# Will this change to a Trainium2 kernel pass its check?

The kernel runs 4 model parts in a row (aimv2, gmlpb, mamba370, rnnt) on the 8 cores of one Trainium2 chip. It is written with Tile and Bass and kept as a source tree under src/, which a build step joins into one file. The check builds it, runs it in the instruction-level simulator with the race detector on, and compares the outputs with a reference. The source before the change passes.

## The change

~~~diff
--- a/src/aimv2/attention.py
+++ b/src/aimv2/attention.py
@@ -102,7 +102,7 @@
         columns = vectors.turn(k, k.bank[1:3])
         lane, c = turned[2]
         lane.hold(nc.tensor, c)
-        warm(k, k.bank[3], 9)
+        warm(k, k.bank[3], 7)
         finished(k, "goff", *added[2:])
         finished(k, ["wsum", "wdiag", "prow"], (k.pe, counts[3]))
         finished(k, "wposT", *turned[2:])
--- a/src/aimv2/dense.py
+++ b/src/aimv2/dense.py
@@ -51,7 +51,7 @@
         counts = [first_sums(k, 0, bank, cols=cols, late=(gate_up.GROUPS[-1][0], ready[-1])) for bank, cols in pieces]
         sums = gate_up.later(k, 0, (k.bank[1], k.bank[2]))
         ready = dense_in.norm_in(k, [(lambda i=i, p=p: first_out(k, 0, *p, counts[i]), p[1]) for i, p in enumerate(pieces)], k.bank[4])
-        k.stream.issue("wout1")
+        k.stream.issue("down11")
         nc.scalar.preload_act_table_set(GELU)
         left = gate_up.later_out(k, 0, (k.bank[1], k.bank[2]), sums)
         k.io[0].hold(nc.tensor, rows)
--- a/src/aimv2/down.py
+++ b/src/aimv2/down.py
@@ -15,13 +15,10 @@
 def first_sums(k, *args, **kwargs):
     Feed(first_pieces(k, *args, **kwargs)).drain()
     return k.pe.n
-def first_part(k, bank):
-    finished(k, ["x1_0", "x1p"], (k.dve, k.dve(k.nc.vector.tensor_tensor(k["x1p"][:], bank[0:ABC, :], k["x1_0"][:, 512:1024], ALU.add))))
 def first_out(k, n, bank, cols=slice(0, 512), count=None):
     k.pe.hold(k.nc.vector, count)
     place = slice(512 * n + cols.start, 512 * n + cols.stop)
-    x = k["x1p"][:, cols] if n else k["x1_0"][:, place]
-    c = k.dve(k.nc.vector.tensor_tensor(k["y0_0"][:, place], bank[0:ABC, cols], x, ALU.add))
+    c = k.dve(k.nc.vector.tensor_tensor(k["y0_0"][:, place], bank[0:ABC, cols], k["x1_0"][:, place], ALU.add))
     finished(k, "y0_0", (k.dve, c))
     return c
 def rest_sums(k, bank, lo, hi):
--- a/src/aimv2/plan.py
+++ b/src/aimv2/plan.py
@@ -39,7 +39,6 @@
     "hid": (W + 32768, [128, 22, OWN], BF16),
     "sg0": (W + 39808, [128, 3, OWN], BF16),
     "sg1": (W + 40768, [128, 3, OWN], BF16),
-    "x1p": (W + 39808, [ABC, 512], F32),
     "dth": (W + 15488, [128, 5, D], BF16),
     "dpart": (W + 39808, [128, 5, D], F32),
     "xo_0": (W + 59136, [ABC, DIM], BF16),
--- a/src/common/outputs.py
+++ b/src/common/outputs.py
@@ -24,16 +24,15 @@
             k.nc.sync.dma_start(out=to, in_=fro)
 def gather_early(k, after):
     with k.tc.issue_after(after.ins):
-        return gather(k, ("y1_all", 768, 512, _tokens(k["y1"], ABC)))
-def store_early(k, y1):
+        return gather(k, ("y1_all", 768, 512, _tokens(k["y1"], ABC)), ("y0_all", 768, 1024, _tokens(k["y0_0"], ABC)))
+def store_early(k, y1, y0):
     mark = k.nc.dram_tensor("mark", [1, 16], BF16)
-    with k.tc.issue_after(k.nc.sync.dma_start(out=mark[:, :], in_=k["recv5_1"][0:1, 0, 0, 0:16]).ins):
+    with k.tc.issue_after(k.nc.sync.dma_start(out=mark[:, :], in_=k["recv5_1"][0:1, 0, 0:16]).ins):
         store(k, k.outs[1], y1[:])
+        store(k, k.outs[0][0:768, :], y0[:])
 def late(k, after):
     with k.tc.issue_after(after.ins):
-        y0, y2, rest, y3 = gather(k, ("y0_all", 768, 1024, _tokens(k["y0_0"], ABC)), ("y2_all", 512, 1024, _tokens(k["y2"], AB)),
-                                  ("y0_rest", 512, 1024, _last(k["y0_1"])), ("y3_all", 480, 512, _halves(k["y3"])))
-    store(k, k.outs[0][0:768, :], y0[:])
+        y2, rest, y3 = gather(k, ("y2_all", 512, 1024, _tokens(k["y2"], AB)), ("y0_rest", 512, 1024, _last(k["y0_1"])), ("y3_all", 480, 512, _halves(k["y3"])))
     store(k, k.outs[2], y2[:])
     store(k, k.outs[0][768:1280, :], rest[:])
     store(k, k.outs[3], y3[:], by=None)
--- a/src/common/vectors.py
+++ b/src/common/vectors.py
@@ -2,13 +2,13 @@
 from src.common.arena import CONST, RECV
 from src.common.dims import BF16, F32, SEQ
 from src.common.pe import flip, flip_out
-FIRST = {"gmlpb_g_a0": 0, "gmlpb_b_a0": 4, "mamba370_g_a": 8, "mamba370_g_o": 16, "taps": 18, "rnnt_g_m": 34, "rnnt_b_m": 38, "rnnt_b_mup": 42,
-         "rnnt_b_in": 58, "rnnt_b_o": 70, "aimv2_g_m": 74}
-ROWS = 82
+FIRST = {"gmlpb_g_a0": 0, "gmlpb_b_a0": 4, "mamba370_g_a": 8, "mamba370_g_o": 16, "taps": 32, "rnnt_g_m": 48, "rnnt_b_m": 52, "rnnt_b_mup": 56,
+         "rnnt_b_in": 72, "rnnt_b_o": 84, "aimv2_g_m": 88, "own_g_o": 96}
+ROWS = 98
 DT_BIAS, A_LOG, SKIP, B_S = slice(0, 4), slice(4, 8), slice(8, 10), slice(10, 202)
 PLAN = {
     "rows": (CONST + 3488, [ROWS, 128], BF16),
-    "cols": (CONST + 1280, [128, ROWS], F32),
+    "cols": (CONST + 768, [128, ROWS], F32),
     "urows": (CONST + 4032, [14, 128], BF16),
     "ucols": (CONST + 4384, [128, 14], F32),
     "brows": (RECV + 10240, [65, 202], BF16),
@@ -30,7 +30,9 @@
     for row, cols in ((0, slice(0, 128)), (32, slice(0, 64)), (64, slice(64, 128))):
         k.pool(nc.gpsimd.memset(k["blhs"][row:row + 1, cols], 1.0))
     for name, lo in FIRST.items():
-        if name != "taps":
+        if name == "own_g_o":
+            lane.dma(start(out=rows[lo:lo + 2, :], in_=ins["mamba370_g_o"][bass.ds(pid * 256, 256)].rearrange("(k p) -> k p", p=128)))
+        elif name != "taps":
             src = ins[name].rearrange("(k p) -> k p", p=128)
             lane.dma(start(out=rows[lo:lo + src.shape[0], :], in_=src))
     taps, lo = ins["mamba370_taps"], FIRST["taps"]
--- a/src/gmlpb/dense_out.py
+++ b/src/gmlpb/dense_out.py
@@ -1,5 +1,5 @@
 from src.aimv2 import gate_up
-from src.aimv2.down import first_part, first_pieces, release, rest_out, rest_sums
+from src.aimv2.down import first_out, release, rest_out, rest_sums
 from src.common.dims import ABC, ALU, LN_EXP
 from src.common.pe import Feed, warm
 from src.common.section import behind, finished, section
@@ -20,6 +20,9 @@
                 for i in range(2):
                     half = slice(64 * i, 64 * i + 64)
                     dve.hold(nc.tensor, dve(nc.vector.tensor_tensor(prod[half, tiles], k["recv3_1"][half].rearrange("p (j i) t -> p i j t", i=2)[:, i], u[half, tiles], ALU.mult)))
+            if g == 0:
+                dve.hold(nc.sync)
+                k.stream.issue("down12")
             for t in range(4 * g, 4 * g + 4):
                 mm = nc.tensor.matmul(k.bank[5][0:ABC, :], prod[:, t, :], k[f"wout{t // 6}"][:, t % 6, :], start=False, stop=t == 11)
         c = pe(mm)
@@ -30,19 +33,17 @@
         pe.hold(nc.vector, c)
         added = dve(nc.vector.tensor_tensor(y[:], k.bank[5][0:ABC, :], k["y0_0"][:, 0:512], ALU.add))
         finished(k, "y1", (dve, added))
-        first = Feed(first_pieces(k, 1, k.bank[7], 0, 16))
-        first.take(8)
+        k.first.take(8)
         sent = norm_in(k, added, k.bank[6])
         finished(k, "send4", (dve, sent))
         dve.hold(nc.tensor, multiplied)
         copied = turned(k, added, k.bank[1])
         finished(k, "y1T", (k.act, copied))
-        first.drain()
+        k.first.drain()
         summed = pe.n
         rest = Feed(rest_sums(k, k.bank[0], 0, 8))
         rest.drain()
-        pe.hold(nc.vector, summed)
-        first_part(k, k.bank[7])
+        first_out(k, 1, k.bank[7], count=summed)
         summed = pe.n
         release(k, 0)
         last = warm(k, k.bank[4], 1, 64)
--- a/src/gmlpb/plan.py
+++ b/src/gmlpb/plan.py
@@ -8,7 +8,7 @@
     "y1": (W + 15552, [ABC, DIM], BF16),
     "wposT": (W + 20480, [128, CORES, T], BF16),
     "goff": (W + 41728, [128, 2, T], F32),
-    "wsum": (CONST + 1632, [ABC, CORES], F32),
+    "wsum": (CONST + 4448, [ABC, CORES], F32),
     "wdiag": (W + 51200, [ABC + 1, CORES, ABC], BF16),
     "brow": (W + 47872, [128, HALF], BF16),
     "gxn": (W + 50976, [ABC, DIM], BF16),
--- a/src/gmlpb/spatial.py
+++ b/src/gmlpb/spatial.py
@@ -1,5 +1,7 @@
 from src.aimv2 import gate_up
+from src.aimv2.down import first_pieces
 from src.common.dims import ALU
+from src.common.pe import Feed
 from src.common.section import behind, finished, section
 from src.gmlpb.config import parts
 from src.mamba370.weights import tap_diagonals
@@ -17,7 +19,7 @@
                     if not started:
                         started = True
                         pe.hold(nc.sync, pe(mm))
-                        k.stream.issue("down10")
+                        k.stream.issue("wout1")
                 pe.hold(nc.vector, pe(mm))
                 out, off = (t.rearrange("p (c t) -> p c t", c=4) for t in (ps[:, 0:384], k["goff"][:, q, 384 * th:384 * th + 384]))
                 copied.append((k.dve, k.dve(nc.vector.scalar_tensor_tensor(k[f"send3_{q}"][:, 4 * th:4 * th + 4, :], out, k["ucols"][:, 12 + q:13 + q], off, ALU.mult, ALU.add))))
@@ -30,7 +32,8 @@
         tap_diagonals(k)
         k.dve.hold(nc.tensor, copied[1][1])
         sums = gate_up.later(k, 2, k.bank[0:2])
-        pe.hold(nc.sync, sums[0])
-        k.stream.issue("down11")
         gate_up.later_tanh(k, 2, k.bank[0], sums[0])
+        k.first = Feed(first_pieces(k, 1, k.bank[7]))
+        k.first.take(4)
+        finished(k, "bank7", (pe, sums[1]))
 
--- a/src/main.py
+++ b/src/main.py
@@ -18,8 +18,6 @@
         "mamba370_dt_bias": (EIGHT,),
         "mamba370_a_log": (EIGHT,),
         "mamba370_skip": (EIGHT,),
-        "mamba370_g_o": (EIGHT,),
-        "mamba370_w_o": (EIGHT, None),
         "rnnt_h0": (EIGHT, None),
     }
 def tile_stack_aimv2_gmlpb_mamba370_rnnt_kernel(tc, ins, outs):
--- a/src/mamba370/loads.py
+++ b/src/mamba370/loads.py
@@ -6,8 +6,10 @@
 def _pg(k):
     return [((ALL, ALL, slice(0, 256)), k.ins["mamba370_w_u"][:, 2048:2304].rearrange("(k p) n -> p k n", p=128)),
             ((ALL, ALL, slice(256, 260)), k.ins["mamba370_w_dt"].rearrange("(k p) n -> p k n", p=128))]
-def _out(k):
-    return [(ALL, k.ins["mamba370_w_o"].rearrange("(f p) n -> p f n", p=128))]
+def _out(h):
+    return lambda k: [(ALL, k.ins["mamba370_w_o"][1024 * h:1024 * h + 1024, 0:512].rearrange("(k p) n -> p k n", p=128))]
+def _own(k):
+    return [(ALL, k.ins["mamba370_w_o"][bass.ds(k.core * 256, 256), 512:1024].rearrange("(f p) n -> p f n", p=128))]
 W_IN = [("wzv", [128, 2, 8, 256], _zv), ("wpg", [128, 8, 260], _pg), ("wf", [128, 4, 772], None)]
-W_OUT = [("mwo", [128, 2, 1024], _out)]
+W_OUT = [*[(f"mwo{h}", [128, 8, 512], _out(h)) for h in range(2)], ("mwos", [128, 2, 512], _own)]
 
--- a/src/mamba370/mix.py
+++ b/src/mamba370/mix.py
@@ -45,9 +45,9 @@
         s.mark(f"R{h}", k.pe, last)
     def finish(self, f):
         k, s = self.k, self.s
-        gated = k[f"gated{f}"][:].rearrange("p c l -> p (c l)")
+        send = k[f"send5_{f}"][:].rearrange("p c l -> p (c l)")
         s.need(k.nc.vector, f"R{2 * f}", f"R{2 * f + 1}", f"Uz{f}")
-        for out, mix, gate in zip(cores(gated), time(self.acc[f][:]), cores(k["zs"][:, f, :])):
+        for out, mix, gate in zip(cores(send), time(self.acc[f][:]), cores(k["zs"][:, f, :])):
             last = k.nc.vector.tensor_tensor(out, mix, gate, ALU.mult)
         s.mark(f"F{f}", k.dve, last)
 
--- a/src/mamba370/own.py
+++ b/src/mamba370/own.py
@@ -1,7 +1,8 @@
-from src.common.dims import AB, ALU, BF16, CORES
+from src.common.dims import AB, ACT, ALU, BF16, CORES
 from src.common.pe import flip, flip_out, mm
 from src.common.norms import rstd
 from src.common.section import finished
+from src.common.vectors import column
 from src.mamba370.config import INNER
 def norm_in(k, ready, bank):
     nc, dve, act, y, st = k.nc, k.dve, k.act, k["y1"], k["mstats"]
@@ -17,14 +18,37 @@
     view, c = flip(k, bank, k["y1"][0:AB, :], AB, 4)
     k.pe.hold(k.nc.scalar, c)
     return k.act(k.nc.scalar.copy(k["y1T"][:], view))
-def scale(k, bank):
+def gains(k, tiles, engine, lane):
+    for t in tiles:
+        w, g = k[f"mwo{t // 8}"][:, t % 8], column(k, "mamba370_g_o", 16)[:, t:t + 1]
+        last = engine.activation(w, w, ACT.Copy, scale=g) if engine is k.nc.scalar else engine.tensor_scalar(w, w, g, None, ALU.mult)
+    return lane, lane(last)
+def squares(k):
+    nc, (m0, m1) = k.nc, (k[f"recv5_{f}"] for f in range(2))
+    first = k.act(nc.scalar.activation(k["sq"][:, 0], m0[:], ACT.Square))
+    return first, k.dve(nc.vector.tensor_tensor(k["sq"][:, 1], m1[:], m1[:], ALU.mult))
+def scale(k, squared, bank):
+    for f, lane in enumerate((k.act, k.dve)):
+        lane.hold(k.nc.tensor, squared[f])
+        for c in range(CORES):
+            last = mm(k, bank[:, 0:AB], k["ones"][:], k["sq"][:, f, c, :], f == c == 0, f == 1 and c == CORES - 1)
+    return rstd(k, k["mrs"][:], bank[:, 0:AB], [(k.pe, k.pe(last))], 1 / INNER)
+def w_out(k, bank):
+    out = _tiles(bank)
+    for f in range(2):
+        for c in range(CORES):
+            for t in range(4):
+                tile = 2 * c + f
+                last = mm(k, out[:, t], k[f"mwo{tile // 8}"][:, tile % 8, 128 * t:128 * t + 128], k[f"recv5_{f}"][:, c, :], f == c == t == 0, f == 1 and c == 7)
+        if f:
+            k.pe(last)
+        yield
+    for h in range(2):
+        k.stream.release(f"mwo{h}", k.pe, k.pe.n)
+def add_up(k, piece, bank):
+    out = _tiles(bank)[:, 2 * piece:2 * piece + 2]
     for c in range(CORES):
-        last = mm(k, bank[:, 0:AB], k["ones"][:], k["recv5_1"][:, c, 2, :], c == 0, c == CORES - 1)
-    return rstd(k, k["mrs"][:], bank[:, 0:AB], [(k.pe, k.pe(last))], 1 / INNER)
-def add_up(k, piece, bank):
-    out = _tiles(bank)[:, 2 * (piece % 2):2 * (piece % 2) + 2]
-    for c in range(CORES):
-        last = mm(k, out, k["ident"][:], k[f"recv5_{piece}"][:, c, 0:2, :], piece % 2 == c == 0, c == CORES - 1)
+        last = mm(k, out, k["ident"][:], k[f"recvb_{piece}"][:, c, :, :], piece == c == 0, c == CORES - 1)
     return k.pe(last)
 def _tiles(bank):
     return bank[:, 0:4 * AB].rearrange("p (t a) -> p t a", t=4)
--- a/src/mamba370/partial.py
+++ b/src/mamba370/partial.py
@@ -1,35 +1,26 @@
-from src.common.dims import ACT, ALU
+from src.common.dims import ALU
 from src.common.vectors import column
-PIECES = ((0, 1), (2, 3), (4, 5), (6, 7))
-BANKS = ((1, "Uz1"), (2, "Uz0"), (5, "X2"), (7, "vd"), (3, "F0"), (6, "X3"), (4, "F1"), (1, "O0"))
+BANKS = ((3, "F0"), (6, "X3"), (4, "F1"), (1, "Uz1"))
 class Partial:
     def __init__(self, k, s):
         self.k, self.s = k, s
     def gain(self):
         k, nc = self.k, self.k.nc
-        k.stream.ready(nc.vector, "mwo")
+        k.stream.ready(nc.vector, "mwos")
         for f in range(2):
-            last = nc.vector.tensor_scalar(k["mwo"][:, f], k["mwo"][:, f], column(k, "mamba370_g_o", 2)[:, f:f + 1], None, ALU.mult)
+            last = nc.vector.tensor_scalar(k["mwos"][:, f], k["mwos"][:, f], column(k, "own_g_o", 2)[:, f:f + 1], None, ALU.mult)
         self.s.mark("wo", k.dve, last)
-    def product(self, t, *features):
+    def product(self, t):
         k, s, nc = self.k, self.s, self.k.nc
         number, reader = BANKS[t]
         s.need(nc.tensor, "wo", reader)
-        for f in features:
+        for f in range(2):
             s.need(nc.tensor, f"F{f}")
-            last = nc.tensor.matmul(k.bank[number][:], k["mwo"][:, f, 128 * t:128 * t + 128], k[f"gated{f}"][:].rearrange("p c l -> p (c l)"), start=f == 0, stop=f == 1)
+            last = nc.tensor.matmul(k.bank[number][:], k["mwos"][:, f, 128 * t:128 * t + 128], k[f"send5_{f}"][:].rearrange("p c l -> p (c l)"), start=f == 0, stop=f == 1)
         s.mark(f"Y{t}", k.pe, last)
     def out(self, t, engine, lane):
         k, s = self.k, self.s
         s.need(engine, f"Y{t}")
         copy = engine.copy if engine is k.nc.scalar else engine.tensor_copy
-        s.mark(f"O{t}", lane, copy(k[f"send5_{t // 2}"][:, :, t % 2, :], k.bank[BANKS[t][0]][:].rearrange("p (c l) -> p c l", c=8)))
-    def square(self, f):
-        k, s = self.k, self.s
-        s.need(k.nc.scalar, f"F{f}", "L3")
-        s.mark(f"Q{f}", k.act, k.nc.scalar.activation(k[f"msq{f}"][:], k[f"gated{f}"][:], ACT.Square))
-    def squares(self):
-        k, s = self.k, self.s
-        s.need(k.nc.vector, "Q0", "Q1")
-        s.mark("Q", k.dve, k.nc.vector.tensor_tensor(k["send5_1"][:, :, 2, :], k["msq0"][:], k["msq1"][:], ALU.add))
+        s.mark(f"O{t}", lane, copy(k[f"sendb_{t // 2}"][:, :, t % 2, :], k.bank[BANKS[t][0]][:].rearrange("p (c l) -> p c l", c=8)))
 
--- a/src/mamba370/plan.py
+++ b/src/mamba370/plan.py
@@ -32,18 +32,15 @@
     "th1": (W + 1024, [128, T], BF16),
     "th2": (W + 2048, [128, T], BF16),
     "th3": (W + 3072, [128, T], BF16),
-    "gated0": (EXTRA + 6144, [128, CORES, AB], BF16),
-    "gated1": (EXTRA + 7168, [128, CORES, AB], BF16),
-    "msq0": (W + 30720, [128, CORES, AB], BF16),
-    "msq1": (W + 31744, [128, CORES, AB], BF16),
-    "send5_0": (W + 24576, [128, CORES, 2, AB], BF16),
-    "send5_1": (W + 26624, [128, CORES, 3, AB], BF16),
-    "send5_2": (W, [128, CORES, 2, AB], BF16),
-    "send5_3": (W + 2048, [128, CORES, 2, AB], BF16),
-    "recv5_0": (RECV, [128, CORES, 2, AB], BF16),
-    "recv5_1": (RECV + 2048, [128, CORES, 3, AB], BF16),
-    "recv5_2": (RECV + 5120, [128, CORES, 2, AB], BF16),
-    "recv5_3": (RECV + 12800, [128, CORES, 2, AB], BF16),
+    "send5_0": (EXTRA + 6144, [128, CORES, AB], BF16),
+    "send5_1": (EXTRA + 7168, [128, CORES, AB], BF16),
+    "recv5_0": (RECV + 12800, [128, CORES, AB], BF16),
+    "recv5_1": (RECV + 13824, [128, CORES, AB], BF16),
+    "sendb_0": (W, [128, CORES, 2, AB], BF16),
+    "sendb_1": (W + 2048, [128, CORES, 2, AB], BF16),
+    "recvb_0": (RECV, [128, CORES, 2, AB], BF16),
+    "recvb_1": (RECV + 2048, [128, CORES, 2, AB], BF16),
+    "sq": (W + 26624, [128, 2, CORES, AB], BF16),
     "y2": (W + 22528, [AB, DIM], BF16),
     "y1T": (W + 19712, [128, 4, AB], BF16),
     "mrs": (W + 6144, [128, AB], F32),
--- a/src/mamba370/sequence.py
+++ b/src/mamba370/sequence.py
@@ -1,10 +1,9 @@
-from src.aimv2.down import first_out, first_pieces
 from src.common.lanes import Steps
-from src.common.pe import Feed, warm
+from src.common.pe import warm
 from src.common.section import behind, finished, section
-from src.mamba370 import link, steps
+from src.mamba370 import link, own, steps
 from src.mamba370.mix import Mix
-from src.mamba370.partial import PIECES, Partial
+from src.mamba370.partial import Partial
 from src.mamba370.project import Project, in_order
 from src.rnnt.loads import biases
 EXP = "exp_and_others"
@@ -16,7 +15,7 @@
         p, mix, part = Project(k, s), Mix(k, s, bank[5:7]), Partial(k, s)
         in_order(k, s)
         s.need(nc.sync, "in4")
-        k.stream.issue("rup0")
+        k.stream.issue("rin1")
         rows = biases(k, k.io[0])
         p.dense("3", bank[1])
         steps.sizes(k, s, bank[7])
@@ -35,7 +34,6 @@
         p.evac("1", *act)
         p.conv("2", bank[3])
         steps.rows_out(k, s, bank[7])
-        part.gain()
         p.conv("3", bank[4])
         p.tanh("2")
         mix.spread(0)
@@ -83,39 +81,27 @@
         mix.join(2)
         mix.far(3)
         mix.product(2)
-        tail = Feed(first_pieces(k, 1, bank[0], 16))
-        s.need(nc.tensor, "behind")
-        tail.take(3)
         p.silu("z0")
         mix.finish(0)
-        part.square(0)
-        for t in range(4):
-            part.product(t, 0)
         mix.join(3)
         mix.product(3)
         mix.finish(1)
-        tail.drain()
-        summed = k.pe.n
-        part.square(1)
+        part.gain()
+        gained = [own.gains(k, tiles, *engine) for tiles, engine in ((range(0, 5), dve), (range(10, 14), act))]
         for t in range(4):
-            part.product(t, 1)
-        part.out(0, *dve)
-        part.out(1, *act)
-        part.squares()
-        part.out(2, *dve)
-        part.out(3, *act)
-        for t in range(4, 8):
-            part.product(t, 0, 1)
+            part.product(t)
             part.out(t, *(act if t % 2 else dve))
-        first_out(k, 1, bank[0], count=summed)
+        gained += [own.gains(k, tiles, *engine) for tiles, engine in ((range(5, 10), dve), (range(14, 16), act))]
+        for h in range(2):
+            finished(k, f"mwo{h}", *gained)
         finished(k, "pre", s.at["C0"])
         finished(k, "u", s.at["K1"])
         finished(k, [f"th{n}" for n in range(4)], s.at["Uz0"])
         finished(k, "bmd", (k.io[0], rows))
-        for i, tiles in enumerate(PIECES):
-            finished(k, f"send5_{i}", *[s.at[f"O{t}"] for t in tiles], *([s.at["Q"]] if i == 1 else []))
-        k.stream.release("mwo", *s.at["Y7"])
+        for f in range(2):
+            finished(k, f"send5_{f}", s.at[f"F{f}"])
+            finished(k, f"sendb_{f}", s.at[f"O{2 * f}"], s.at[f"O{2 * f + 1}"])
+        k.stream.release("mwos", *s.at["Y3"])
         behind(k)
-        s.need(nc.tensor, "O3")
         warm(k, k.bank[7], 1)
 
--- a/src/rnnt/last.py
+++ b/src/rnnt/last.py
@@ -4,7 +4,7 @@
 from src.common.section import behind, finished, section
 from src.mamba370 import own
 from src.rnnt import drive, loop, mlp
-LOADS = {2: "rdn0", 5: "rdn1"}
+LOADS = {0: "rup0", 2: "rup1", 4: "rdn0", 6: "rdn1"}
 def last(k):
     nc = k.nc
     with section(k, "last"):
@@ -13,14 +13,14 @@
         state = loop.first(k, k.bank[5])
         drive.biases(k, state)
         first_n = loop.early(k, state)
-        k.pe.hold(nc.sync, first_n)
-        k.stream.issue("rup1")
         padded = k.pool(nc.gpsimd.memset(k["trC"][:], 0.0))
-        own.add_up(k, 0, k.bank[2])
-        scale = own.scale(k, k.bank[3])
-        summed = own.add_up(k, 1, k.bank[2])
+        squared = own.squares(k)
+        product = Feed(own.w_out(k, k.bank[2]))
+        product.take()
+        scale = own.scale(k, squared, k.bank[3])
+        product.drain()
         nc.scalar.preload_act_table_set(SIGMOID)
-        ready = own.add(k, scale, k.bank[2], summed, "y2T0")
+        ready = own.add(k, scale, k.bank[2], k.pe.n, "y2T0")
         driven = drive.drive(k, ready)
         k.pool.hold(nc.vector, padded)
         at, rest = {}, Feed(rest_sums(k, k.bank[0], 8, 22))
@@ -31,7 +31,7 @@
             if i in (0, 4):
                 at["rows"] = own.rows(k, at.get("second", ready), k.bank[2], f"y2T{i // 4}")
             if i in (1, 2):
-                at["sums"] = own.add_up(k, i + 1, k.bank[3])
+                at["sums"] = own.add_up(k, i - 1, k.bank[3])
             if i:
                 rest.take(1)
             if i == 7:
--- a/src/schedule.py
+++ b/src/schedule.py
@@ -11,16 +11,17 @@
 from src.rnnt.last import last
 from src.rnnt import loads as rnnt_loads
 LOADS = [*gmlpb_loads.POSITION, *aimv2_loads.FIRST, mamba_loads.W_IN[0], gmlpb_loads.W_OUT[0], *mamba_loads.W_IN[1:], *aimv2_loads.DOWN[0],
-         *gmlpb_loads.W_IN, gmlpb_loads.W_OUT[1], *aimv2_loads.DOWN[1][:2], *mamba_loads.W_OUT, aimv2_loads.DOWN[1][2], *rnnt_loads.GATES[2:],
+         *gmlpb_loads.W_IN, *aimv2_loads.DOWN[1][:2], gmlpb_loads.W_OUT[1], aimv2_loads.DOWN[1][2], *mamba_loads.W_OUT, *rnnt_loads.GATES[2:],
          *rnnt_loads.GATES[:2], *rnnt_loads.DENSE]
 SLOT = [*range(14), 1,
         0, 14, 2, 3,
         4, 5, 6,
         7, 0, 2,
-        8, 9, 10,
-        13, 11,
-        2, 12, 7, 14,
-        1, 8, 0, 3, 9]
+        8, 9,
+        10, 11,
+        13, 12, 0,
+        2, 7, 1, 14,
+        10, 3, 4, 8, 0]
 def run(k):
     attention(k)
     turn = "R e S t -> S e R t"
@@ -34,11 +35,10 @@
     arrived = k.nc.gpsimd.tensor_copy(k["ghalf"][0:1, 0:1], k["recv4"][0:1, 0, 0, 0:1])
     early = outputs.gather_early(k, arrived)
     sequence(k)
-    part = lambda i: (k[f"recv5_{i}"][:], k[f"send5_{i}"][:], "R p S q l -> S p R q l")
-    exchange.send(k, part(0), part(1))
-    arrived = k.nc.gpsimd.tensor_copy(k["ghalf"][0:1, 1:2], k["recv5_1"][0:1, 0, 0, 0:1])
+    exchange.send(k, *[(k[f"recv5_{f}"][:], k[f"send5_{f}"][:], "R p S l -> S p R l") for f in range(2)])
+    arrived = k.nc.gpsimd.tensor_copy(k["ghalf"][0:1, 1:2], k["recv5_1"][0:1, 0, 0:1])
     with k.tc.issue_after(arrived.ins):
-        exchange.send(k, part(2), part(3))
+        exchange.send(k, *[(k[f"recvb_{i}"][:], k[f"sendb_{i}"][:], "R p S q l -> S p R q l") for i in range(2)])
     outputs.store_early(k, *early)
     last(k)
     outputs.late(k, arrived)
~~~

## Review

The diff changes the SLOT and LOADS lists of src/schedule.py and many stream.issue names. This read of src/schedule.py asks how LOADS and SLOT are paired.

~~~text
$ cat -n src/schedule.py | sed -n '1,50p'
1	from src.aimv2 import loads as aimv2_loads
2	from src.aimv2.attention import attention
3	from src.aimv2.dense import dense
4	from src.common import exchange, outputs
5	from src.common.dims import ABC
6	from src.gmlpb import loads as gmlpb_loads
7	from src.gmlpb.dense_out import dense_out
8	from src.gmlpb.spatial import spatial
9	from src.mamba370 import loads as mamba_loads
10	from src.mamba370.sequence import sequence
11	from src.rnnt.last import last
12	from src.rnnt import loads as rnnt_loads
13	LOADS = [*gmlpb_loads.POSITION, *aimv2_loads.FIRST, mamba_loads.W_IN[0], gmlpb_loads.W_OUT[0], *mamba_loads.W_IN[1:], *aimv2_loads.DOWN[0],
14	         *gmlpb_loads.W_IN, gmlpb_loads.W_OUT[1], *aimv2_loads.DOWN[1][:2], *mamba_loads.W_OUT, aimv2_loads.DOWN[1][2], *rnnt_loads.GATES[2:],
15	         *rnnt_loads.GATES[:2], *rnnt_loads.DENSE]
16	SLOT = [*range(14), 1,
17	        0, 14, 2, 3,
18	        4, 5, 6,
19	        7, 0, 2,
20	        8, 9, 10,
21	        13, 11,
22	        2, 12, 7, 14,
23	        1, 8, 0, 3, 9]
24	def run(k):
25	    attention(k)
26	    turn = "R e S t -> S e R t"
27	    exchange.send(k, (k["recv1a"][:], k["send1a"][:], turn), (k["recv1b"][:], k["send1b"][:], turn))
28	    dense(k)
29	    exchange.send(k, (k["recv2"][0:ABC], k["gvn"][:].rearrange("p (s f) -> p s f", s=8), "R t S f -> S t R f"))
30	    spatial(k)
31	    exchange.send(k, *[(k[f"recv3_{q}"][:], k[f"send3_{q}"][:], "R f S t -> S f R t") for q in range(2)])
32	    dense_out(k)
33	    exchange.send(k, (k["recv4"][:], k["send4"][:], "R p q l -> S p R q l"))
34	    arrived = k.nc.gpsimd.tensor_copy(k["ghalf"][0:1, 0:1], k["recv4"][0:1, 0, 0, 0:1])
35	    early = outputs.gather_early(k, arrived)
36	    sequence(k)
37	    part = lambda i: (k[f"recv5_{i}"][:], k[f"send5_{i}"][:], "R p S q l -> S p R q l")
38	    exchange.send(k, part(0), part(1))
39	    arrived = k.nc.gpsimd.tensor_copy(k["ghalf"][0:1, 1:2], k["recv5_1"][0:1, 0, 0, 0:1])
40	    with k.tc.issue_after(arrived.ins):
41	        exchange.send(k, part(2), part(3))
42	    outputs.store_early(k, *early)
43	    last(k)
44	    outputs.late(k, arrived)
~~~

LOADS is a flat list joined from sections' lists, SLOT gives a slot number for each; the pairing code is not in this file. This grep over src follows the stream name of the diff: which lines issue, release, or make ready each load, and where is the stream class?

~~~text
$ grep -rnE 'stream\.|SLOT|class Stream|LOADS|\.ready\(|^(DOWN|GATES|DENSE|W_IN|W_OUT|FIRST|POSITION) ?=|def release|release\(' src
src/main.py:27:    k.stream = Stream(k, schedule.LOADS, schedule.SLOT)
src/aimv2/down.py:10:        k.stream.ready(nc.tensor, f"down{n}{f // 8}")
src/aimv2/down.py:31:            k.stream.ready(nc.tensor, f"down{n}{f // 8}")
src/aimv2/down.py:37:def release(k, *pieces):
src/aimv2/down.py:40:            k.stream.release(f"down{n}{j}", k.pe, k.pe.n)
src/aimv2/project.py:12:            k.stream.ready(nc.tensor, f"wo{h // 4}")
src/aimv2/project.py:28:                k.stream.release(f"wo{j}", k.pe, c)
src/aimv2/dense.py:17:        k.stream.issue("wout0")
src/aimv2/dense.py:23:        k.stream.issue("wpg")
src/aimv2/dense.py:32:        k.stream.take(nc.vector)
src/aimv2/dense.py:40:                k.stream.issue(ISSUE[g])
src/aimv2/dense.py:54:        k.stream.issue("wout1")
src/aimv2/attention.py:43:        k.stream.issue("gate4")
src/aimv2/loads.py:10:FIRST = [(f"wo{j}", [128, 4, 1024], _cols("aimv2_w_o", 0, 1024, 512 * j, 512 * j + 512)) for j in range(2)]
src/aimv2/loads.py:14:DOWN = [[(f"down{n}{j}", [128, 8, 512], _down(n, j, cnt)) for j, cnt in enumerate((8, 8, 6))] for n in range(2)]
src/aimv2/gate_up.py:20:            k.stream.ready(k.nc.tensor, name)
src/aimv2/gate_up.py:28:                k.stream.release(f"{m}{f // 4}", k.pe, k.pe.n)
src/aimv2/gate_up.py:30:                k.stream.release("gu5", k.pe, k.pe.n)
src/schedule.py:13:LOADS = [*gmlpb_loads.POSITION, *aimv2_loads.FIRST, mamba_loads.W_IN[0], gmlpb_loads.W_OUT[0], *mamba_loads.W_IN[1:], *aimv2_loads.DOWN[0],
src/schedule.py:16:SLOT = [*range(14), 1,
src/common/section.py:6:    k.stream.restart()
src/common/arena.py:9:SLOT = 8 * KB
src/common/arena.py:10:SLOTS = 14
src/common/arena.py:11:EXTRA = RING + SLOT * SLOTS
src/common/stream.py:1:from src.common.arena import RING, SLOT, SLOTS
src/common/stream.py:4:class Stream:
src/common/stream.py:7:        self.lane = [Lane(k.tc, f"slot{s}") for s in range(SLOTS + 1)]
src/common/stream.py:24:        return self.k.place(name, RING + SLOT * s, shape)
src/common/stream.py:38:    def release(self, name, lane, count, last=True):
src/common/vectors.py:5:FIRST = {"gmlpb_g_a0": 0, "gmlpb_b_a0": 4, "mamba370_g_a": 8, "mamba370_g_o": 16, "taps": 18, "rnnt_g_m": 34, "rnnt_b_m": 38, "rnnt_b_mup": 42,
src/gmlpb/dense_in.py:28:        k.stream.ready(nc.tensor, name)
src/gmlpb/dense_in.py:53:            k.stream.ready(nc.tensor, *[name for name, *_ in pieces])
src/gmlpb/dense_in.py:61:        k.stream.release(f"win{j}", pe, pe.n)
src/gmlpb/dense_out.py:13:        k.stream.ready(nc.tensor, "wout0", "wout1")
src/gmlpb/dense_out.py:29:            k.stream.release(f"wout{h}", pe, c)
src/gmlpb/dense_out.py:47:        release(k, 0)
src/gmlpb/offset.py:6:    k.stream.ready(nc.scalar, name)
src/gmlpb/offset.py:18:        k.stream.release(f"wp{h}", k.pool, c)
src/gmlpb/loads.py:23:POSITION = [(f"wp{h}", [ABC, 4, T], _w_pos(h)) for h in range(2)]
src/gmlpb/loads.py:24:W_IN = [(f"win{j}", [128, 4, 1024], _w_in(j)) for j in (1, 2, 0)]
(68 lines in all)
~~~

The list shows Stream in src/common/stream.py line 4, built in src/main.py line 27, with issue calls in src/aimv2/dense.py and src/aimv2/attention.py; the list was cut at 40 of 68. This read asks how a load picks its slot, what it waits for, and what ready and release do.

~~~text
$ cat -n src/common/stream.py | sed -n '1,60p'
1	from src.common.arena import RING, SLOT, SLOTS
2	from src.common.lanes import Lane
3	from src.common.section import finished
4	class Stream:
5	    def __init__(self, k, loads, slots):
6	        self.k, self.loads, self.next = k, loads, 0
7	        self.lane = [Lane(k.tc, f"slot{s}") for s in range(SLOTS + 1)]
8	        self.slot = {load[0]: s for load, s in zip(loads, slots, strict=True)}
9	        self.holder, self.freed = {}, set()
10	        self.credit, self.arrival = {}, {}
11	        k.lanes += self.lane
12	        k.loose |= set(self.lane)
13	    def restart(self):
14	        self.credit, self.arrival = {}, {}
15	    def take(self, engine):
16	        name, shape, _ = self.loads[self.next]
17	        s = self.slot[name]
18	        old = self.holder.get(s)
19	        assert old is None or old in self.freed, f"{name} would overwrite {old}, which is still in use"
20	        for lane, count in self.credit.pop(s, ()):
21	            lane.hold(engine, count)
22	        self.holder[s] = name
23	        self.next += 1
24	        return self.k.place(name, RING + SLOT * s, shape)
25	    def issue(self, upto):
26	        k = self.k
27	        while upto not in self.holder.values() or self.holder[self.slot[upto]] != upto:
28	            name, _, parts = self.loads[self.next]
29	            t, lane = self.take(k.nc.sync), self.lane[self.slot[name]]
30	            for where, src in parts(k):
31	                lane.dma(k.nc.sync.dma_start(out=t[where], in_=src))
32	            self.arrival[name] = lane.n
33	            finished(k, name, (lane, lane.n))
34	    def ready(self, engine, *names):
35	        for name in names:
36	            if name in self.arrival:
37	                self.lane[self.slot[name]].hold(engine, self.arrival[name])
38	    def release(self, name, lane, count, last=True):
39	        s = self.slot[name]
40	        arrived = [(self.lane[s], self.arrival[name])] if name in self.arrival else []
41	        finished(self.k, name, *arrived, (lane, count))
42	        if last:
43	            self.credit[s] = ((lane, count),)
44	            self.freed.add(name)
~~~

The class answers: issue walks LOADS in order, take asserts that the slot's old holder is in freed and holds the released count on the engine it is given, nc.sync from issue, and place puts the tile at RING plus SLOT times the number. This grep over src/rnnt asks for the rnnt load list's shapes and the issue, release and ready calls of the rnnt part.

~~~text
$ grep -rnE 'stream\.(issue|release|ready)|^LOADS|LOADS\[|GATES|DENSE|ISSUE|\(f?"(rup|rin|rdn|rg)[^"]*", \[' src/rnnt
src/rnnt/drive.py:4:GATES = (("r", 0, 4), ("n", 2, 5), ("z", 1, 6))
src/rnnt/drive.py:9:    for _, gate, bank in GATES:
src/rnnt/drive.py:15:    k.stream.ready(nc.tensor, "rin0", "rin1")
src/rnnt/drive.py:18:    for name, gate, bank in GATES:
src/rnnt/drive.py:25:        k.stream.release(f"rin{h}", pe, pe.n)
src/rnnt/last.py:7:LOADS = {2: "rdn0", 5: "rdn1"}
src/rnnt/last.py:17:        k.stream.issue("rup1")
src/rnnt/last.py:30:                k.stream.issue(LOADS[i])
src/rnnt/loop.py:26:    k.stream.ready(k.nc.tensor, "rback0", "rback1")
src/rnnt/loop.py:60:        k.stream.release(f"rback{h}", pe, pe.n)
src/rnnt/mlp.py:15:    k.stream.ready(k.nc.tensor, "rwo")
src/rnnt/mlp.py:61:    k.stream.ready(nc.tensor, "rup0", "rup1", "rdn0", "rdn1")
src/rnnt/mlp.py:95:        k.stream.release(name, pe, c)
src/rnnt/loads.py:6:GATES = [(f"rin{h}", [128, 2, 3, 512], _gates("rnnt_w_in", h)) for h in range(2)]
src/rnnt/loads.py:7:GATES += [(f"rback{h}", [128, 2, 3, 512], _gates("rnnt_w_back", h)) for h in range(2)]
src/rnnt/loads.py:8:DENSE = [("rwo", [128, 4, 512], _plain("rnnt_w_o", 0, 512, 0, 512))]
src/rnnt/loads.py:9:DENSE += [(f"rup{h}", [128, 4, 1024], _plain("rnnt_w_mup", 1024 * h, 1024, 0, 512)) for h in range(2)]
src/rnnt/loads.py:10:DENSE += [(f"rdn{h}", [128, 8, 512], _plain("rnnt_w_mdown", 0, 512, 1024 * h, 1024 * h + 1024)) for h in range(2)]
~~~

The diff rewrites the release and issue order of the sequence section. This read of src/mamba370/sequence.py asks which steps precede the tail.

~~~text
$ cat -n src/mamba370/sequence.py | sed -n '10,89p'
10	EXP = "exp_and_others"
11	def sequence(k):
12	    nc, bank = k.nc, k.bank
13	    act, dve = (nc.scalar, k.act), (nc.vector, k.dve)
14	    with section(k, "mamba_sequence"):
15	        s = Steps(k)
16	        p, mix, part = Project(k, s), Mix(k, s, bank[5:7]), Partial(k, s)
17	        in_order(k, s)
18	        s.need(nc.sync, "in4")
19	        k.stream.issue("rup0")
20	        rows = biases(k, k.io[0])
21	        p.dense("3", bank[1])
22	        steps.sizes(k, s, bank[7])
23	        p.evac("3", *dve)
24	        p.dense("2", bank[2])
25	        steps.logs(k, s, bank[7])
26	        nc.scalar.preload_act_table_set(EXP)
27	        p.dense("0", bank[0])
28	        p.evac("2", *dve)
29	        steps.softplus(k, s)
30	        steps.run(k, s, bank[7])
31	        p.dense("1", bank[1], "E3")
32	        p.evac("0", *act)
33	        steps.parts(k, s, bank[7])
34	        steps.rows(k, s, bank[7])
35	        p.evac("1", *act)
36	        p.conv("2", bank[3])
37	        steps.rows_out(k, s, bank[7])
38	        part.gain()
39	        p.conv("3", bank[4])
40	        p.tanh("2")
41	        mix.spread(0)
42	        p.silu("2")
43	        mix.spread(1)
44	        p.tanh("3")
45	        mix.cut(0)
46	        p.conv("1", bank[3], "U2")
47	        p.silu("3")
48	        mix.near(0)
49	        mix.cut(1)
50	        p.conv("0", bank[4], "U3")
51	        p.tanh("1")
52	        mix.near(1)
53	        link.links(k, s, [bank[2], bank[0], bank[7]])
54	        p.silu("1")
55	        p.tanh("0")
56	        p.dense("z1", bank[1], "E1")
57	        link.diagonal(k, s)
58	        mix.far(0)
59	        p.silu("0")
60	        link.behind(k, s)
61	        mix.acc = bank[3:5]
62	        mix.spread(2)
63	        mix.skip(0, "U1")
64	        link.turn_values(k, s, bank[7], "behind")
65	        mix.far(1)
66	        mix.cut(2)
67	        mix.join(0)
68	        mix.spread(3)
69	        mix.skip(1, "U0")
70	        p.dense("z0", bank[2], "behind")
71	        k.stream.release("wf", k.pe, k.pe.n)
72	        p.tanh("z1")
73	        link.values(k, s, bank[7])
74	        mix.near(2)
75	        mix.product(0)
76	        mix.cut(3)
77	        mix.join(1)
78	        mix.far(2)
79	        mix.product(1)
80	        p.silu("z1")
81	        p.tanh("z0")
82	        mix.near(3)
83	        mix.join(2)
84	        mix.far(3)
85	        mix.product(2)
86	        tail = Feed(first_pieces(k, 1, bank[0], 16))
87	        s.need(nc.tensor, "behind")
88	        tail.take(3)
89	        p.silu("z0")
~~~

The rnnt loads are rin, rback (6144 bytes in each partition by shape) then rwo, rup and rdn; the sequence read showed one issue at line 19. The diff issues down11 in dense and wout1 early in spatial, into slots 9 and 10. This grep asks which gate and up tiles FIRST lists, and in which order, which with SLOT gives their slots.

~~~text
$ grep -rnE . src/aimv2/loads.py
1:import concourse.bass as bass
2:from src.common.dims import A, AB, ABC, B, C, D
3:ALL = slice(None)
4:def _cols(name, lo, n, k0=0, k1=1024):
5:    return lambda k: [(ALL, k.ins[name][k0:k1, lo:lo + n].rearrange("(k p) n -> p k n", p=128))]
6:def _two(lo, n):
7:    return lambda k: [((ALL, i), k.ins[f"aimv2_w_{m}"][:, lo:lo + n].rearrange("(k p) n -> p k n", p=128)) for i, m in enumerate(("gate", "up"))]
8:def _down(n, j, cnt):
9:    return lambda k: [((ALL, slice(0, cnt)), k.ins["aimv2_w_down"][1024 * j:1024 * j + 128 * cnt, 512 * n:512 * n + 512].rearrange("(k p) n -> p k n", p=128))]
10:FIRST = [(f"wo{j}", [128, 4, 1024], _cols("aimv2_w_o", 0, 1024, 512 * j, 512 * j + 512)) for j in range(2)]
11:for _j in range(5):
12:    FIRST += [(f"{m}{_j}", [128, 8, 512], _cols(f"aimv2_w_{m}", 512 * _j, 512)) for m in ("gate", "up")]
13:FIRST += [("gu5", [128, 2, 8, 256], _two(2560, 256))]
14:DOWN = [[(f"down{n}{j}", [128, 8, 512], _down(n, j, cnt)) for j, cnt in enumerate((8, 8, 6))] for n in range(2)]
15:def x_tile(k, i):
16:    k.io[i].dma(k.nc.sync.dma_start(out=k[f"xt{i}"][:], in_=k.ins["aimv2_x"][128 * i:128 * i + 128, :]))
17:def gain(k, lane):
18:    lane.dma(k.nc.sync.dma_start(out=k["garows"][:], in_=k.ins["aimv2_g_a"].rearrange("(p k) -> p k", k=8)))
19:def qkv_weight(k, n, lane):
20:    lane.dma(k.nc.sync.dma_start(out=k["wqkv"][:, "qkv".index(n)], in_=k.ins[f"aimv2_w_{n}"].rearrange("(p k) n -> p k n", k=8)))
21:def own_rows(k, lane, pid):
22:    nc, x, abc, d = k.nc, k.ins["aimv2_x"], k["xo_0"], k["xo_1"]
23:    lane.dma(nc.gpsimd.dma_start(out=abc[0:A, :], in_=x[0:480, :].rearrange("(i r) f -> i r f", i=10)[:, bass.ds(pid * 6, 6), :]))
24:    for out, lo, hi, n in ((abc[A:AB, :], 480, 512, B), (abc[AB:ABC, :], 512, 768, C)):
25:        lane.dma(nc.gpsimd.dma_start(out=out, in_=x[lo:hi, :][bass.ds(pid * n, n), :]))
26:    for n in range(2):
27:        lane.dma(nc.gpsimd.dma_start(out=d[D * n:D * n + D, :], in_=x[768:1280, 512 * n:512 * n + 512][bass.ds(pid * D, D), :]))
28:    return lane.n
~~~

For the holders of slots 8 to 12, the release line 28 of src/aimv2/gate_up.py was printed by the earlier grep. This read asks in which group each gate or up tile is released.

~~~text
$ cat -n src/aimv2/gate_up.py | sed -n '1,75p'
1	from src.common.dims import ABC, ACT, ALU, D, OWN
2	from src.common.lanes import Ring
3	AHEAD = [(0, 3), (3, 3)]
4	WHOLE = [(6, 2)]
5	PART = [(8, 5), (13, 5), (18, 4)]
6	GROUPS = AHEAD + WHOLE + PART
7	LATER = [(8, 4), (12, 5), (17, 5)]
8	FIRST, LAST, ALL = (0, ABC), (ABC, D), (0, OWN)
9	def _weight(k, which, f):
10	    if f < 20:
11	        name = f"{('gate', 'up')[which]}{f // 4}"
12	        return name, k[name][:, :, 128 * (f % 4):128 * (f % 4) + 128]
13	    return "gu5", k["gu5"][:, which, :, 128 * (f - 20):128 * (f - 20) + 128]
14	def _sums(k, pair, tiles, tokens, width, free=True):
15	    (f0, cnt), (t0, n) = tiles, tokens
16	    for f in range(f0, f0 + cnt):
17	        counts = []
18	        for which in range(2):
19	            name, w = _weight(k, which, f)
20	            k.stream.ready(k.nc.tensor, name)
21	            at = width * (f - f0) + (t0 if width == OWN else 0)
22	            for kt in range(8):
23	                last = k.nc.tensor.matmul(pair[which][:, at:at + n], w[:, kt, :], k["h2T"][:, kt, t0:t0 + n], start=kt == 0, stop=kt == 7)
24	            if f == f0 + cnt - 1 or f % 4 == 3:
25	                counts.append(k.pe(last))
26	        if free and (f % 4 == 3 or f == 21):
27	            for m in ("gate", "up") if f < 20 else ():
28	                k.stream.release(f"{m}{f // 4}", k.pe, k.pe.n)
29	            if f == 21:
30	                k.stream.release("gu5", k.pe, k.pe.n)
31	    return counts
32	def ahead(k, g, pair):
33	    _sums(k, pair, AHEAD[g], LAST, OWN, False)
34	def later(k, g, pair):
35	    return _sums(k, pair, LATER[g], LAST, D)
36	def _tokens(g, bank):
37	    return bank[:, 0:D * LATER[g][1]].rearrange("p (i t) -> p i t", t=D)
38	def later_tanh(k, g, bank, count):
39	    k.pe.hold(k.nc.scalar, count)
40	    k.dve.hold(k.nc.scalar)
41	    return k.act(k.nc.scalar.activation(k["dth"][:, 0:LATER[g][1]], _tokens(g, bank), ACT.Tanh, scale=0.5))
42	def later_mul(k, g, pair, count=0):
43	    nc, (f0, cnt) = k.nc, LATER[g]
44	    part = k["dpart"][:, 0:cnt]
45	    k.dve(nc.vector.scalar_tensor_tensor(part, k["dth"][:, 0:cnt], 1.0, _tokens(g, pair[0]), ALU.add, ALU.mult))
46	    k.pe.hold(nc.vector, count)
47	    k.dve.hold(nc.vector)
48	    return k.dve(nc.vector.scalar_tensor_tensor(k["hid"][:, f0:f0 + cnt, ABC:OWN], part, 0.5, _tokens(g, pair[1]), ALU.mult, ALU.mult))
49	def later_out(k, g, pair, counts):
50	    k.act.hold(k.nc.vector, later_tanh(k, g, pair[0], counts[0]))
51	    return later_mul(k, g, pair, counts[1])
52	def gate_up(k, ready, behind):
53	    nc, act, dve, hid = k.nc, k.act, k.dve, k["hid"]
54	    banks = Ring([(k.bank[2 * i], k.bank[2 * i + 1]) for i in range(2)])
55	    for lane, c in ready:
56	        lane.hold(nc.tensor, c)
57	    sg_read = {}
58	    for g, (f0, cnt) in enumerate(GROUPS):
59	        pair = banks.take(nc.tensor)
60	        tokens, width = (FIRST, OWN) if g < 2 else (ALL, OWN) if g < 3 else (FIRST, ABC)
61	        read = _sums(k, pair, (f0, cnt), tokens, width, g < 3)
62	        sg = k[f"sg{g % 2}"][:].rearrange("p i t -> p (i t)")[:, 0:width * cnt].rearrange("p (i t) -> p i t", t=width)
63	        view = [p[:, 0:width * cnt].rearrange("p (i t) -> p i t", t=width) for p in pair]
64	        k.pe.hold(nc.scalar, read[0])
65	        if g >= 2:
66	            dve.hold(nc.scalar, sg_read[g - 2])
67	        c = act(nc.scalar.activation(sg, view[0], ACT.Silu))
68	        act.hold(nc.vector, c)
69	        k.pe.hold(nc.vector, read[1])
70	        sg_read[g] = dve(nc.vector.tensor_tensor(hid[:, f0:f0 + cnt, 0:width], sg, view[1], ALU.mult))
71	        banks.give((act, c), (dve, sg_read[g]))
72	        behind(g)
73	    return [sg_read[g] for g in range(len(GROUPS))]
~~~

The class makes release precede issue in program order. This read of src/aimv2/dense.py asks where the releases of the gate and up tiles stand relative to the issue at line 54 that the diff renames to down11.

~~~text
$ cat -n src/aimv2/dense.py | sed -n '1,70p'
1	from src.aimv2 import gate_up
2	from src.aimv2.down import first_out, first_sums
3	from src.aimv2.project import Own
4	from src.common import vectors
5	from src.common.dims import ACT, GELU, LN_EXP, SILU
6	from src.common.section import finished, section
7	from src.gmlpb import dense_in
8	from src.gmlpb.loads import constants
9	from src.gmlpb.position import Turn, pad
10	from src.mamba370 import weights
11	ISSUE = {1: "down01", 2: "win1", 4: "win2", 5: "win0"}
12	def dense(k):
13	    nc = k.nc
14	    with section(k, "aimv2_dense"):
15	        own, turn = Own(k), Turn(k)
16	        rows = constants(k, k.io[0])
17	        k.stream.issue("wout0")
18	        own.last_sums()
19	        own.sums(0)
20	        own.last_root()
21	        c = own.sums(1)
22	        k.pe.hold(nc.sync, c)
23	        k.stream.issue("wpg")
24	        ready = [own.last_turn(k.bank[6])]
25	        own.root()
26	        turn.tiles(k.bank[4:6], 0)
27	        for lane, c in ready:
28	            lane.hold(nc.tensor, c)
29	        gate_up.ahead(k, 0, (k.bank[0], k.bank[1]))
30	        ready += own.turn((k.bank[7], k.bank[6]))
31	        gate_up.ahead(k, 1, (k.bank[2], k.bank[3]))
32	        k.stream.take(nc.vector)
33	        nc.scalar.preload_act_table_set(SILU)
34	        for _ in range(2):
35	            copied = turn.copy(nc.scalar, k.act)
36	        def behind(g):
37	            if g == 0:
38	                pad(k, nc.vector, k.dve, "wposT")
39	            if g in ISSUE:
40	                k.stream.issue(ISSUE[g])
41	            if g == 1:
42	                weights.halves(k)
43	            if 2 <= g <= 4:
44	                weights.fold(k, g - 2)
45	        ready = gate_up.gate_up(k, ready, behind)
46	        nc.scalar.preload_act_table_set(LN_EXP)
47	        k.act(nc.scalar.activation(k["hf"][:], k["spread"][:, vectors.A_LOG], ACT.Exp))
48	        copied[0].hold(nc.tensor, copied[1])
49	        k.dve.hold(nc.tensor, ready[-2])
50	        pieces = [(k.bank[0], slice(0, 384)), (k.bank[4], slice(384, 512))]
51	        counts = [first_sums(k, 0, bank, cols=cols, late=(gate_up.GROUPS[-1][0], ready[-1])) for bank, cols in pieces]
52	        sums = gate_up.later(k, 0, (k.bank[1], k.bank[2]))
53	        ready = dense_in.norm_in(k, [(lambda i=i, p=p: first_out(k, 0, *p, counts[i]), p[1]) for i, p in enumerate(pieces)], k.bank[4])
54	        k.stream.issue("wout1")
55	        nc.scalar.preload_act_table_set(GELU)
56	        left = gate_up.later_out(k, 0, (k.bank[1], k.bank[2]), sums)
57	        k.io[0].hold(nc.tensor, rows)
58	        k.io[0].hold(nc.vector, rows)
59	        done = dense_in.second_half(k, ready, [k.bank[b] for b in (0, 4, 1)], left)
60	        nc.scalar.preload_act_table_set(LN_EXP)
61	        c = dense_in.norm_second(k, done)
62	        ready = dense_in.rstd_second(k, c)
63	        send = dense_in.scale_second(k, ready)
64	        finished(k, "gvn", (k.dve, send))
65	        nc.scalar.preload_act_table_set(GELU)
66	        banks = [k.bank[b] for b in (3, 6, 7)]
67	        k.act.hold(nc.tensor, done[0])
68	        counts = dense_in.first_half(k, banks)
69	        k.act.hold(nc.tensor, done[2])
70	        turn.tiles(k.bank[0:2], 2)
~~~

FIRST gives gate2 and up2 slots 8 and 9, gate3 and up3 slots 10 and 11, gate4 and up4 slots 12 and 13, gu5 slot 1. LATER group 0 covers tiles 8 to 11, so dense line 52 frees slots 8 and 9 before the renamed issue. Does later for group 1, which frees slots 10 and 11, precede the wout1 issue in src/gmlpb/spatial.py?

~~~text
$ cat -n src/gmlpb/spatial.py | sed -n '1,36p'
1	from src.aimv2 import gate_up
2	from src.common.dims import ALU
3	from src.common.section import behind, finished, section
4	from src.gmlpb.config import parts
5	from src.mamba370.weights import tap_diagonals
6	def spatial(k):
7	    nc, pe = k.nc, k.pe
8	    with section(k, "gmlpb_spatial"):
9	        recv, wposT = k["recv2"], k["wposT"]
10	        copied, started = [], False
11	        for q in range(2):
12	            for th in range(2):
13	                ps = k.bank[2 * q + th]
14	                for c in range(8):
15	                    for rows, cols in parts(q):
16	                        mm = nc.tensor.matmul(ps[rows, 0:384], recv[:, c, cols], wposT[:, c, 384 * th:384 * th + 384], start=c == 0, stop=c == 7)
17	                    if not started:
18	                        started = True
19	                        pe.hold(nc.sync, pe(mm))
20	                        k.stream.issue("down10")
21	                pe.hold(nc.vector, pe(mm))
22	                out, off = (t.rearrange("p (c t) -> p c t", c=4) for t in (ps[:, 0:384], k["goff"][:, q, 384 * th:384 * th + 384]))
23	                copied.append((k.dve, k.dve(nc.vector.scalar_tensor_tensor(k[f"send3_{q}"][:, 4 * th:4 * th + 4, :], out, k["ucols"][:, 12 + q:13 + q], off, ALU.mult, ALU.add))))
24	        for q in range(2):
25	            finished(k, f"send3_{q}", copied[2 * q + 1])
26	        for b in range(2, 4):
27	            finished(k, f"bank{b}", copied[b])
28	        behind(k)
29	        k.dve.hold(nc.vector)
30	        tap_diagonals(k)
31	        k.dve.hold(nc.tensor, copied[1][1])
32	        sums = gate_up.later(k, 2, k.bank[0:2])
33	        pe.hold(nc.sync, sums[0])
34	        k.stream.issue("down11")
35	        gate_up.later_tanh(k, 2, k.bank[0], sums[0])
~~~

This grep over src asks where later for each group is called, and where tiles near the cols, wsum, rows, recvb, recv5 and RECV addresses are placed.

~~~text
$ grep -rnE 'gate_up\.later\(|\((CONST|RECV|EXTRA)( \+ [0-9]+)?, \[|^(CONST|RECV|RING|KB|W|EXTRA)\b.*=' src
src/aimv2/plan.py:24:    "send1a": (RECV + 14848, [128, 8, ABC], BF16),
src/aimv2/plan.py:25:    "send1b": (EXTRA + 6144, [128, 8, D], BF16),
src/aimv2/plan.py:26:    "mx": (CONST + 5216, [128, 10, 4], F32),
src/aimv2/plan.py:27:    "nm": (CONST + 5376, [128, 10], F32),
src/aimv2/plan.py:28:    "rinv": (CONST + 5440, [128, 12], F32),
src/aimv2/plan.py:29:    "recv1a": (RECV, [128, 8, ABC], BF16),
src/aimv2/plan.py:30:    "recv1b": (RECV + 1536, [128, 8, D], BF16),
src/aimv2/dense.py:52:        sums = gate_up.later(k, 0, (k.bank[1], k.bank[2]))
src/aimv2/dense.py:71:        sums = gate_up.later(k, 1, (k.bank[2], k.bank[4]))
src/common/arena.py:3:KB = 1024
src/common/arena.py:5:CONST = 0
src/common/arena.py:6:RECV = 6 * KB
src/common/arena.py:8:RING = 86 * KB
src/common/arena.py:11:EXTRA = RING + SLOT * SLOTS
src/common/consts.py:4:    "ident": (CONST, [128, 128], BF16),
src/common/consts.py:5:    "ones": (CONST + 256, [128, 128], BF16),
src/common/consts.py:6:    "causal": (CONST + 512, [128, 128], BF16),
src/common/consts.py:7:    "eps": (CONST + 2944, [128, 1], F32),
src/common/consts.py:8:    "fold": (CONST + 2976, [128, 128], F32),
src/common/consts.py:9:    "scrap": (CONST + 5184, [128, 1], F32),
src/common/consts.py:10:    "causalf": (CONST + 5504, [128, 128], F32),
src/common/consts.py:11:    "onef": (CONST + 6016, [128, 1], F32),
src/common/consts.py:12:    "heads": (CONST + 6048, [12, 4], BF16),
src/common/vectors.py:10:    "rows": (CONST + 3488, [ROWS, 128], BF16),
src/common/vectors.py:11:    "cols": (CONST + 1280, [128, ROWS], F32),
src/common/vectors.py:12:    "urows": (CONST + 4032, [14, 128], BF16),
src/common/vectors.py:13:    "ucols": (CONST + 4384, [128, 14], F32),
src/common/vectors.py:14:    "brows": (RECV + 10240, [65, 202], BF16),
src/common/vectors.py:15:    "blhs": (RECV + 10752, [65, 128], BF16),
src/common/vectors.py:16:    "spread": (CONST + 4672, [128, 202], BF16),
src/common/vectors.py:17:    "prow": (RECV + 8704, [128, 768], BF16),
src/common/vectors.py:18:    "hf": (CONST + 4352, [128, 4], F32),
src/common/vectors.py:19:    "h0": (CONST + 1664, [SEQ, 512], BF16),
src/common/vectors.py:20:    "ghalf": (CONST + 4640, [128, 4], F32),
src/gmlpb/plan.py:11:    "wsum": (CONST + 1632, [ABC, CORES], F32),
src/gmlpb/plan.py:23:    "recv2": (RECV + 2560, [128, CORES, 192], BF16),
src/gmlpb/plan.py:24:    "recv3_0": (RECV + 5632, [128, CORES, ABC], BF16),
src/gmlpb/plan.py:25:    "recv3_1": (RECV + 7168, [128, CORES, ABC], BF16),
src/gmlpb/spatial.py:32:        sums = gate_up.later(k, 2, k.bank[0:2])
src/mamba370/plan.py:12:    "recv4": (RECV + 8704, [128, CORES, 4, AB], BF16),
(49 lines in all)
~~~

Line 71 of src/aimv2/dense.py calls later for group 1, so slots 10 and 11 are freed before spatial; that closes the early wout1 and down12 issues. The added own.gains in the diff touches mwo0 and mwo1 with no ready call. Which ready, issue or take calls in src/mamba370 could cover these tiles on the vector and scalar engines?

~~~text
$ grep -rnE 'stream|\.lane|arrival|mwo|"in4"|wait|drain\(' src/mamba370
src/mamba370/partial.py:10:        k.stream.ready(nc.vector, "mwo")
src/mamba370/partial.py:12:            last = nc.vector.tensor_scalar(k["mwo"][:, f], k["mwo"][:, f], column(k, "mamba370_g_o", 2)[:, f:f + 1], None, ALU.mult)
src/mamba370/partial.py:20:            last = nc.tensor.matmul(k.bank[number][:], k["mwo"][:, f, 128 * t:128 * t + 128], k[f"gated{f}"][:].rearrange("p c l -> p (c l)"), start=f == 0, stop=f == 1)
src/mamba370/project.py:13:    s.mark("in4", k.dve, nc.vector.tensor_copy(hT[:, :, 480:512].rearrange("p k (c j) -> p k c j", c=CORES), recv[:, :, :, A:AB].rearrange("p c k j -> p k c j")))
src/mamba370/sequence.py:2:from src.common.lanes import Steps
src/mamba370/sequence.py:18:        s.need(nc.sync, "in4")
src/mamba370/sequence.py:19:        k.stream.issue("rup0")
src/mamba370/sequence.py:71:        k.stream.release("wf", k.pe, k.pe.n)
src/mamba370/sequence.py:97:        tail.drain()
src/mamba370/sequence.py:117:        k.stream.release("mwo", *s.at["Y7"])
src/mamba370/weights.py:11:    k.stream.ready(nc.vector, name)
src/mamba370/weights.py:19:    k.stream.release(name, dve, dve(last), last=part > 0)
src/mamba370/loads.py:12:W_OUT = [("mwo", [128, 2, 1024], _out)]
~~~

Stream.restart is called from src/common/section.py line 6, printed by the earlier grep. This read asks whether a section itself makes the engines wait for DMA arrivals inside it, or only at its borders.

~~~text
$ cat -n src/common/section.py | sed -n '1,60p'
1	from contextlib import contextmanager
2	@contextmanager
3	def section(k, name):
4	    for lane in k.lanes:
5	        lane.restart()
6	    k.stream.restart()
7	    k.used, k.early, done = {}, {}, {}
8	    with k.tc.tile_critical(name=name, done=done):
9	        yield
10	        ends = [(lane, lane.n) for lane in k.lanes if lane.n and lane not in k.loose]
11	        for tensor_name, tensor in k.used.items():
12	            for lane, count in k.early.get(tensor_name, ends):
13	                done.setdefault((lane.sem, count), []).append(tensor[:])
14	        for lane in k.lanes:
15	            if lane.n:
16	                done.setdefault((lane.sem, lane.n), [])
17	    k.used = None
18	def finished(k, names, *at):
19	    last = {}
20	    for lane, count in at:
21	        last[lane] = max(count, last.get(lane, 0))
22	    at = tuple(last.items())
23	    for n in [names] if isinstance(names, str) else names:
24	        k.early[n] = at
25	def behind(k):
26	    t = k["scrap"]
27	    k.dve(k.nc.vector.memset(t[0:1, 0:1], 0.0))
28	    k.act(k.nc.scalar.copy(t[32:33, 0:1], k["eps"][32:33, :]))
29	    if k.pool.n:
30	        k.pool.hold(k.nc.gpsimd)
31	        k.pool(k.nc.gpsimd.memset(t[64:65, 0:1], 0.0))
~~~

The section code adds no wait for a load inside a section, and the grep of src/mamba370 showed ready calls at partial.py:10 and weights.py:11, none for mwo0 or mwo1. Open are the bytes at CONST + 768 and W + 26624, and lane details of src/common/lanes.py. Does the check report the unguarded reads in own.gains?

## Verdict

1. The change renumbers the slots, replaces mwo by mwo0, mwo1 and mwos, and scales mwo0 and mwo1 in the sequence section.
2. Slots: dense.py:52 frees gate2 and up2 (8, 9) before down11; dense.py:71 frees gate3 and up3 (10, 11) before wout1 and down12; spatial's later group 2 frees 12 and 13 before mwo1 and mwo0. These close the take assertion of stream.py:19 there.
3. Memory: recv5_0 begins at RECV + 12800, where recv4 likely ends; rin1 takes 6144 bytes of slot 14, just below send5_0 at EXTRA + 6144. Neighbours of cols at CONST + 768 and sq at W + 26624 were not all read and stay open.
4. Arrival: issue("rin1") loads mwo0 and mwo1 on nc.sync inside the section. stream.py:34-37 makes an engine wait for a load only through ready; section.py:8-16 adds no wait inside a section.
5. Before, Partial.gain called ready(nc.vector, "mwo") ahead of its access. Now it calls ready for mwos alone, whose slot lane is 0. own.gains reads and writes mwo0 on vector and mwo1 on scalar and vector with no ready for slots 13 and 12. Between part.gain and the first own.gains calls no line makes the scalar engine wait for vector.
6. This weighs most: the DMA write of mwo1 and the first in-place scaling on scalar are unordered, however early the data arrives. The likely result is a data race.

Forecast: data race.

## The check

~~~text
tile_stack_aimv2_gmlpb_mamba370_rnnt.py: 52 modules, 2233 lines
E   concourse.bass_interp.WorkerRaceCondition: Worker process crashed during simulation: 1 (exit code 1), 2 (exit code 1), 3 (exit code 1), 4 (exit code 1), 5 (exit code 1), 6 (exit code 1), 7 (exit code 1), 8 (exit code 1)
E   Worker 1 raised bass_rust.RaceCondition: Single-core race (core 0)
E   READ(timed_kernel/mwo1_3578) without proper synchronization with prior op WRITE(timed_kernel/mwo1_3578) that updates slot12 to 32, but this READ only waited on slot12 >= 16. The prior op is SDMA packets on HWDGE queue of SP (qSPDynamicHW) engines 0,1,2,3,4,5,6,7,8,9,10,11,12,13,14,15 (#60 on engine 0).
E   Prior Instruction I-3579 :  SP DMACopy wait:S[DMAHOSTGEN0_88]>=16 out=[dt.bfloat16@timed_kernel/mwo1_3578_set:[[4096, 128], [512, 8], [1, 512]]] in=[dt.bfloat16@mamba370_w_o_set+1048576:[[1024, 128], [131072, 8], [1, 512]]] queue=qSPDynamicHW mode=Copy oob_is_err=True cce_op=AluOpType.bypass single_packet=False ant_dge_precooked=True  update:S[slot12]+=16 layer=timed_kernel
E   Current Instruction I-3897 : ACT Activation out=[dt.bfloat16@timed_kernel/mwo1_3578_set+1024:[[4096, 128], [1, 512]]] in=[dt.bfloat16@timed_kernel/mwo1_3578_set+1024:[[4096, 128], [1, 512]], 0, dt.float32@timed_kernel/cols_1246_set+26:[[98, 128], [1, 1]], 0] func=ActivationFunctionType.Copy  layer=timed_kernel
E   Prior WRITE AP: PhysicalAccessPattern(ap=[[4096, 128], [512, 8], [1, 512]], offset=0, dtype=dt.bfloat16, dynamic_ap_info=None, memref='timed_kernel/mwo1_3578', memsetref='timed_kernel/mwo1_3578_set', shape_register=None, bass_ap=None)
E   Current READ AP: PhysicalAccessPattern(ap=[[4096, 128], [1, 512]], offset=1024, dtype=dt.bfloat16, dynamic_ap_info=None, memref='timed_kernel/mwo1_3578', memsetref='timed_kernel/mwo1_3578_set', shape_register=None, bass_ap=None)
E   Shadow view of prior WRITE:599
E   Shadow view of current READ:2154
E   Prior Instruction Traceback:
E     File "test_sim_stack_aimv2_gmlpb_mamba370_rnnt.py", line 1161, in test_tile_stack_aimv2_gmlpb_mamba370_rnnt
E       _rtest()
E     File "test_sim_stack_aimv2_gmlpb_mamba370_rnnt.py", line 867, in test_tile_stack_aimv2_gmlpb_mamba370_rnnt
E       _ret = tile_stack_aimv2_gmlpb_mamba370_rnnt_kernel(tc, ins, outs)
E     File "src/main.py:26, in tile_stack_aimv2_gmlpb_mamba370_rnnt_kernel
E       schedule__run(k)
E     File "src/schedule.py:37, in schedule__run
E       mamba370_sequence__sequence(k)
E     File "src/mamba370/sequence.py:18, in mamba370_sequence__sequence
E       k.stream.issue("rin1")
E     File "src/common/stream.py:31, in issue
E       lane.dma(k.nc.sync.dma_start(out=t[where], in_=src))
E   Current Instruction Traceback:
E     File "test_sim_stack_aimv2_gmlpb_mamba370_rnnt.py", line 1161, in test_tile_stack_aimv2_gmlpb_mamba370_rnnt
E       _rtest()
E     File "test_sim_stack_aimv2_gmlpb_mamba370_rnnt.py", line 867, in test_tile_stack_aimv2_gmlpb_mamba370_rnnt
E       _ret = tile_stack_aimv2_gmlpb_mamba370_rnnt_kernel(tc, ins, outs)
E     File "src/main.py:26, in tile_stack_aimv2_gmlpb_mamba370_rnnt_kernel
E       schedule__run(k)
E     File "src/schedule.py:37, in schedule__run
E       mamba370_sequence__sequence(k)
E     File "src/mamba370/sequence.py:90, in mamba370_sequence__sequence
E       gained = [mamba370_own__gains(k, tiles, *engine) for tiles, engine in ((range(0, 5), dve), (range(10, 14), act))]
E     File "src/mamba370/own.py:24, in mamba370_own__gains
E       last = engine.activation(w, w, common_dims__ACT.Copy, scale=g) if engine is k.nc.scalar else engine.tensor_scalar(w, w, g, None, common_dims__ALU.mult)
E   caused by RuntimeError: in instruction I-3897: OpDebugInfo(OpDebugInfoData { op_name: None, tensorizer_id: None, filename: Some("tile_stack_aimv2_gmlpb_mamba370_rnnt.py"), lineno: Some(1359), bass_funcname: Some("mamba370_own__gains"), kernel_name: Some("test_tile_stack_aimv2_gmlpb_mamba370_rnnt:timed_kernel"), 
E   (The other workers' errors are in this exception's `raised`, and on stderr.)
1 failed
~~~

## Finding the cause

The check answered that ACT in own.gains read mwo1 after waiting on slot12 for only 16, while its load raises it to 32. The bytes at CONST + 768 and W + 26624 remain open. This read of src/common/lanes.py, imported by stream.py, asks how hold treats repeated calls, so that a ready per tile can be weighed.

~~~text
$ cat -n src/common/lanes.py | sed -n '1,60p'
1	class Lane:
2	    def __init__(self, tc, name):
3	        self.sem, self.n, self.seen = tc.alloc_semaphore(name), 0, {}
4	    def restart(self):
5	        self.n, self.seen = 0, {}
6	    def __call__(self, inst, by=1):
7	        inst.then_inc(self.sem, by)
8	        self.n += by
9	        return self.n
10	    def dma(self, inst):
11	        return self(inst, 16)
12	    def hold(self, engine, count=None):
13	        count = self.n if count is None else count
14	        if count > self.seen.get(engine.engine, 0):
15	            engine.wait_ge(self.sem, count)
16	            self.seen[engine.engine] = count
17	class Ring:
18	    def __init__(self, items):
19	        self.items, self.turn = list(items), -1
20	        self.credit = [None] * len(self.items)
21	    def take(self, *engines):
22	        self.turn += 1
23	        credit = self.credit[self.turn % len(self.items)]
24	        for lane, count in credit or ():
25	            for engine in engines:
26	                lane.hold(engine, count)
27	        return self.items[self.turn % len(self.items)]
28	    def give(self, *credit):
29	        self.credit[self.turn % len(self.items)] = credit
30	class Steps:
31	    def __init__(self, k):
32	        self.k, self.at, self.reader = k, {}, {}
33	    def need(self, engine, *names):
34	        for name in names:
35	            lane, count = self.at[name]
36	            lane.hold(engine, count)
37	    def mark(self, name, lane, inst):
38	        self.at[name] = (lane, lane(inst))
39	    def take(self, engine, buffer, reader):
40	        if buffer in self.reader:
41	            self.need(engine, self.reader[buffer])
42	        self.reader[buffer] = reader
~~~

The changed text of src/mamba370/own.py is named in the traceback at line 24. This read asks where in gains the wait must stand and which tiles its loop reads.

~~~text
$ cat -n src/mamba370/own.py | sed -n '18,52p'
18	    view, c = flip(k, bank, k["y1"][0:AB, :], AB, 4)
19	    k.pe.hold(k.nc.scalar, c)
20	    return k.act(k.nc.scalar.copy(k["y1T"][:], view))
21	def gains(k, tiles, engine, lane):
22	    for t in tiles:
23	        w, g = k[f"mwo{t // 8}"][:, t % 8], column(k, "mamba370_g_o", 16)[:, t:t + 1]
24	        last = engine.activation(w, w, ACT.Copy, scale=g) if engine is k.nc.scalar else engine.tensor_scalar(w, w, g, None, ALU.mult)
25	    return lane, lane(last)
26	def squares(k):
27	    nc, (m0, m1) = k.nc, (k[f"recv5_{f}"] for f in range(2))
28	    first = k.act(nc.scalar.activation(k["sq"][:, 0], m0[:], ACT.Square))
29	    return first, k.dve(nc.vector.tensor_tensor(k["sq"][:, 1], m1[:], m1[:], ALU.mult))
30	def scale(k, squared, bank):
31	    for f, lane in enumerate((k.act, k.dve)):
32	        lane.hold(k.nc.tensor, squared[f])
33	        for c in range(CORES):
34	            last = mm(k, bank[:, 0:AB], k["ones"][:], k["sq"][:, f, c, :], f == c == 0, f == 1 and c == CORES - 1)
35	    return rstd(k, k["mrs"][:], bank[:, 0:AB], [(k.pe, k.pe(last))], 1 / INNER)
36	def w_out(k, bank):
37	    out = _tiles(bank)
38	    for f in range(2):
39	        for c in range(CORES):
40	            for t in range(4):
41	                tile = 2 * c + f
42	                last = mm(k, out[:, t], k[f"mwo{tile // 8}"][:, tile % 8, 128 * t:128 * t + 128], k[f"recv5_{f}"][:, c, :], f == c == t == 0, f == 1 and c == 7)
43	        if f:
44	            k.pe(last)
45	        yield
46	    for h in range(2):
47	        k.stream.release(f"mwo{h}", k.pe, k.pe.n)
48	def add_up(k, piece, bank):
49	    out = _tiles(bank)[:, 2 * piece:2 * piece + 2]
50	    for c in range(CORES):
51	        last = mm(k, out, k["ident"][:], k[f"recvb_{piece}"][:, c, :, :], piece == c == 0, c == CORES - 1)
52	    return k.pe(last)
~~~

Lane.hold at lanes.py:12-16 skips a wait whose count the engine has already met, so a ready inside the loop costs at most one wait for each tile and engine. The loop of own.gains covers both tiles on vector. Does the check pass with the missing arrival waits in place?

The message names ACT instruction I-3897, the activation of own.gains at src/mamba370/own.py:24, which reads mwo1 after waiting for slot12 at 16 only; the DMA issued at sequence.py:18 raises slot12 to 32. For a Stream load issued in the same section, Stream.ready holds the slot lane of its arrival on the engine (stream.py:34-37), and section.py adds no such wait inside the section. The old Partial.gain held vector for mwo; the changed one holds it for mwos, a different lane, and the added gains calls at sequence.py:90 touch mwo0 on vector and mwo1 on scalar with no ready. The load of mwo1 is thus not ordered with the scaling in place. The added function own.gains in the change set it off.

~~~diff
--- a/src/mamba370/own.py
+++ b/src/mamba370/own.py
@@ -20,6 +20,7 @@
     return k.act(k.nc.scalar.copy(k["y1T"][:], view))
 def gains(k, tiles, engine, lane):
     for t in tiles:
+        k.stream.ready(engine, f"mwo{t // 8}")
         w, g = k[f"mwo{t // 8}"][:, t % 8], column(k, "mamba370_g_o", 16)[:, t:t + 1]
         last = engine.activation(w, w, ACT.Copy, scale=g) if engine is k.nc.scalar else engine.tensor_scalar(w, w, g, None, ALU.mult)
     return lane, lane(last)
~~~

The race on mwo1 should be gone, since vector and scalar then wait for the slot 12 load. The check likely passes; the unread neighbours of cols and sq are the remaining risk.

~~~text
tile_stack_aimv2_gmlpb_mamba370_rnnt.py: 52 modules, 2234 lines
Relative error of output 0 in the simulator: 3.589e-03
Relative error of output 1 in the simulator: 5.473e-03
Relative error of output 2 in the simulator: 7.302e-03
Relative error of output 3 in the simulator: 8.531e-03
1 passed
~~~

## Why

In src/mamba370/sequence.py the changed kernel issues the loads up to rin1, mwo0 and mwo1 among them, and scales both tiles in place in the same section through own.gains. Partial.gain calls ready for mwos, and own.gains called it for neither mwo0 nor mwo1. The check raised RaceCondition: the scalar engine's activation read mwo1 after waiting on slot12 for 16, while the load raises slot12 to 32. One added line, ready ahead of each scaling in own.gains, made the check pass. It covers mwo0 on vector and mwo1 on both engines at once, so the runs do not isolate the vector engine's accesses. Scaling mwo1 on scalar in the section that loaded it failed without a ready on that engine; scaling held where ready came first, as for mwo before the change.

Read before the verdict: src/schedule.py:1-50, src/common/stream.py:1-60, src/mamba370/sequence.py:10-89, src/aimv2/gate_up.py:1-75, src/aimv2/dense.py:1-70, src/gmlpb/spatial.py:1-36, src/common/section.py:1-60.
